# Will this change to a Trainium2 kernel pass its check?

The kernel runs 3 model parts in a row (whispe, codegen350, persimmon) on the 8 cores of one Trainium2 chip. It is written with Tile and Bass and kept as a source tree under src/, which a build step joins into one file. The check builds it, runs it in the instruction-level simulator with the race detector on, and compares the outputs with a reference. The source before the change passes.

## The change

~~~diff
--- a/src/codegen350/tables.py
+++ b/src/codegen350/tables.py
@@ -1,7 +1,7 @@
 from src.common.types import BF
 SEMS = ("tb_tp", "tb_ev", "tb_mm", "tb_out")
 def pe_turn(k):
-    k.pe.wait_ge(k.s["c_ld2"], 16 * 5)
+    k.pe.wait_ge(k.s["c_ld1"], 16 * 6)
     out = k.bank[2][:].bitcast(BF)
     for i, name in enumerate(("cos", "sin")):
         for m in range(4):
--- a/src/common/consts.py
+++ b/src/common/consts.py
@@ -1,48 +1,42 @@
-from src.common.plan import STEP, VECTORS
+from src.common.plan import EARLY, LATE
 from src.common.types import ALU, AX
 NEG = -(2.0 ** 100)
-LOADED = (16 * 5, 16 * 10, 16 * 5)
-BANK = (6, 3, 6)
 SEMS = ("c_pool", "c_ld0", "c_ld1", "c_ld2", "c_cols", "c_vec", "c_sel")
 IDENT, FILLED, SHAPED = 2, 12, 19
 def _row(k, queue, dst, name, sem):
     queue.dma_start(dst, k.ins[name].rearrange("(o n) -> o n", o=1)).then_inc(k.s[sem], 16)
-def _vectors(k, queue, step):
-    for name, parts, cols, first in VECTORS[step]:
-        at = first - STEP[step]
-        _row(k, queue, k.t[f"vrow{step}"][:, 128 * at:128 * (at + parts * cols)], name, f"c_ld{step}")
 def act_early(k):
-    _vectors(k, k.act, 0)
+    for name, _, cols, first in EARLY:
+        _row(k, k.act, k.t["vrow0"][:, 128 * first:128 * (first + cols)], name, "c_ld0")
     _row(k, k.act, k.t["bv"][:], "whispe_b_v", "c_ld0")
-def sp_late(k):
-    _vectors(k, k.sp, 1)
+def sp_rows(k):
     for dst, name in (("bo", "whispe_b_o"), ("bd1", "whispe_b_down"), ("bd2", "codegen350_b_down"), ("bd3", "persimmon_b_down")):
         _row(k, k.sp, k.t[dst][:], name, "c_ld1")
-def sp_third(k):
-    k.sp.wait_ge(k.s["a1_av"], 6)
-    _vectors(k, k.sp, 2)
+def sp_late(k):
+    for name, parts, cols, first in LATE:
+        src = k.ins[name].rearrange("(h p k) -> p h k", h=parts, p=128)
+        at = first - 10
+        dst = k.t["vb"][:, at:at + parts * cols].rearrange("p (h k) -> p h k", h=parts)
+        k.sp.dma_start(dst, src).then_inc(k.s["c_ld2"], 16)
 def sp_angles(k):
     for name in ("cos", "sin"):
-        k.sp.dma_start(k.t[name][:], k.ins["codegen350_" + name].rearrange("(p m) d -> p m d", p=128)).then_inc(k.s["c_ld2"], 16)
-def pe_vector(k, step, i):
-    name, parts, cols, first = VECTORS[step][i]
-    if i == 0:
-        k.pe.wait_ge(k.s[f"c_ld{step}"], LOADED[step])
-    for x in range(parts * cols):
-        h, j, at = x // cols, x % cols, first - STEP[step]
-        row = k.t[f"vrow{step}"][:, 128 * (at + h * cols):128 * (at + h * cols + cols)]
-        mm = k.pe.matmul(k.bank[BANK[step]][:, at + x:at + x + 1], row[:, j::cols], k.t["ones"][0:1, 0:1], start=True, stop=True)
-    if i == len(VECTORS[step]) - 1:
-        mm.then_inc(k.s["c_cols"], 1)
-def pe_columns(k, step):
-    for i in range(len(VECTORS[step])):
-        pe_vector(k, step, i)
-def dve_columns(k, step):
-    bank = k.bank[BANK[step]]
-    k.dve.wait_ge(k.s["c_cols"], step + 1)
-    k.dve.tensor_copy(k.t["vf"][:, STEP[step]:STEP[step + 1]], bank[:, 0:STEP[step + 1] - STEP[step]]).then_inc(k.s["c_vec"], 1)
-    if step == 0:
-        k.dve.tensor_copy(k.t["vb"][:], bank[:, 8:16]).then_inc(k.s["c_vec"], 1)
+        k.sp.dma_start(k.t[name][:], k.ins["codegen350_" + name].rearrange("(p m) d -> p m d", p=128)).then_inc(k.s["c_ld1"], 16)
+def pe_columns(k):
+    k.pe.wait_ge(k.s["c_ld0"], 16 * 5)
+    for name, _, cols, first in EARLY:
+        row = k.t["vrow0"][:, 128 * first:128 * (first + cols)]
+        for j in range(cols):
+            mm = k.pe.matmul(k.bank[6][:, first + j:first + j + 1], row[:, j::cols], k.t["ones"][0:1, 0:1], start=True, stop=True)
+    mm.then_inc(k.s["c_cols"], 1)
+def dve_columns(k):
+    k.dve.wait_ge(k.s["c_cols"], 1)
+    k.dve.tensor_copy(k.t["vf"][:, 0:18], k.bank[6][:, 0:18]).then_inc(k.s["c_vec"], 1)
+    k.dve.tensor_copy(k.t["vb"][:, 0:8], k.bank[6][:, 8:16]).then_inc(k.s["c_vec"], 1)
+def pool_columns(k):
+    k.pool.wait_ge(k.s["c_ld2"], 16 * len(LATE))
+    k.pool.wait_ge(k.s["c_vec"], 2)
+    k.pool.tensor_copy(k.t["vf"][:, 18:98], k.t["vb"][:, 8:88]).then_inc(k.s["c_vec"], 1)
+    k.pool.wait_ge(k.s["c_vec"], 3)
 def pool_ident(k):
     s = k.s["c_pool"]
     k.pool.memset(k.t["ident"][:], 1.0).then_inc(s, 1)
--- a/src/common/plan.py
+++ b/src/common/plan.py
@@ -1,4 +1,4 @@
-from src.common.arena import CONST, END, RING, A, B, Place
+from src.common.arena import CONST, END, RING, B, Place
 from src.common.types import BF, F32, KB
 _C = CONST
 PLACES = {
@@ -6,16 +6,14 @@
     "ones": Place(_C + 256, (128, 128), BF),
     "sel": Place(_C + 512, (128, 176), BF),
     "seltmp": Place(_C + 896, (128, 16, 8), BF),
-    "act0": Place(_C + 3744, (1, 8), F32),
+    "act0": Place(_C + 3808, (1, 8), F32),
     "half": Place(_C + 1152, (128, 8), F32),
     "mask": Place(_C + 1184, (128, 128), BF),
     "maskT": Place(_C + 1440, (128, 128), BF),
     "swap": Place(_C + 1696, (128, 64, 2), BF),
     "spread": Place(_C + 1952, (128, 2, 2, 16, 2), BF),
-    "vb": Place(_C + 2208, (128, 8), BF),
+    "vb": Place(_C + 2208, (128, 88), BF),
     "vrow0": Place(B + 19 * KB, (1, 18 * 128), BF, "start", "norm1"),
-    "vrow1": Place(RING, (1, 40 * 128), BF, "start", "out1"),
-    "vrow2": Place(A + 40 * KB, (1, 40 * 128), BF, "out1", "qkv2"),
     "vf": Place(_C + 2432, (128, 104), F32),
     "bv": Place(_C + 2880, (1, 128), BF),
     "hello": Place(_C + 3456, (2, 8, 16), BF),
@@ -31,12 +29,11 @@
     "stab": Place(_C + 13 * KB, (128, 512), BF),
     "y0": Place(RING + 8 * KB, (96, 1024), BF, "hand2", "end"),
 } | {f"part{i}": Place(RING + 2 * KB * i, (128, 1024), BF, "mlp1", "end") for i in range(4)}
-VECTORS = (
-    (("whispe_g_a", 1, 8, 0), ("whispe_b_a", 1, 8, 8), ("whispe_b_q", 1, 1, 16), ("whispe_b_k", 1, 1, 17)),
-    (("whispe_g_m", 1, 8, 18), ("whispe_b_m", 1, 8, 26), ("whispe_b_up", 1, 4, 34),
-     ("codegen350_g_a", 1, 8, 38), ("codegen350_b_a", 1, 8, 46), ("codegen350_b_up", 1, 4, 54)),
-    (("persimmon_g_m", 2, 8, 58), ("persimmon_b_m", 2, 8, 74), ("persimmon_b_up", 1, 8, 90)),
+EARLY = (("whispe_g_a", 1, 8, 0), ("whispe_b_a", 1, 8, 8), ("whispe_b_q", 1, 1, 16), ("whispe_b_k", 1, 1, 17))
+LATE = (
+    ("whispe_g_m", 1, 8, 18), ("whispe_b_m", 1, 8, 26), ("whispe_b_up", 1, 4, 34),
+    ("codegen350_g_a", 1, 8, 38), ("codegen350_b_a", 1, 8, 46), ("codegen350_b_up", 1, 4, 54),
+    ("persimmon_g_m", 2, 8, 58), ("persimmon_b_m", 2, 8, 74), ("persimmon_b_up", 1, 8, 90),
 )
-STEP = (0, 18, 58, 98)
-COL = {name: first for step in VECTORS for name, _, _, first in step}
+COL = {name: first for name, _, _, first in EARLY + LATE}
 
--- a/src/persimmon/config.py
+++ b/src/persimmon/config.py
@@ -2,9 +2,9 @@
 _UP = tuple((f"wu3{n}", slice(None), "persimmon_w_up", "(s p k) n -> s p k n", dict(s=2, p=128), (n // 2, slice(None), slice(4 * (n % 2), 4 * (n % 2) + 4)), (128, 4, 1024)) for n in range(4))
 _DOWN = tuple((f"wd3{n}", slice(None), "persimmon_w_down", "(p f) n -> p f n", dict(p=128), (slice(None), slice(2 * n, 2 * n + 2)), (128, 2, 2048)) for n in range(4))
 LOADS = (
-    (_UP[0:1], "start", "mlp3", (("mg", 8),)),
-    (_UP[1:2], "start", "mlp3", (("mg", 8),)),
-    (_UP[2:3], "attn1", "mlp3", (("q1_wf", 8), ("q1_fb", 3), ("mg", 8))),
+    (_UP[0:1], "start", "mlp3"),
+    (_UP[1:2], "start", "mlp3"),
+    (_UP[2:3], "attn1", "mlp3", (("q1_wf", 8), ("q1_fb", 3))),
     (_UP[3:4], "mlp1", "mlp3", (("ln_x", 4), ("q2_mm", 3))),
     (_DOWN[0:1], "mlp1", "mlp3", (("ln_x", 4), ("q2_mm", 3))),
     (_DOWN[1:2], "qkv2", "mlp3", (("up", 8),)),
--- a/src/schedule/first.py
+++ b/src/schedule/first.py
@@ -20,15 +20,13 @@
     stream.issue(k, loads, 0)
     for m in (4, 5):
         n1.sp_tokens(k, m)
-    consts.sp_late(k)
     for n in (1, 2, 3, 4):
         stream.issue(k, loads, n)
+    consts.sp_rows(k)
     consts.sp_angles(k)
     o1.sp_own_rows(k)
-    for n in range(5, 8):
-        stream.issue(k, loads, n)
-    consts.sp_third(k)
-    for n in range(8, 15):
+    consts.sp_late(k)
+    for n in range(5, 15):
         stream.issue(k, loads, n)
 def pool(k):
     consts.pool_ident(k)
@@ -41,6 +39,7 @@
     o1.pool_deal(k, 1)
     own.pool_rstd(k, o1.NORM[0])
     own.pool_gather_halves(k, o1.NORM[0], "e20", "hall10")
+    consts.pool_columns(k)
     own.pool_rstd(k, o1.NORM[1])
     k.pool.wait_ge(k.s["r_e20b"], 16)
     own.pool_gather(k, o1.NORM[1], "e21", "hall11")
@@ -60,7 +59,7 @@
     n1.dve_moments(k, 1)
     n1.dve_scale(k, 0)
     n1.dve_moments(k, 2)
-    consts.dve_columns(k, 0)
+    consts.dve_columns(k)
     n1.dve_moments(k, 3)
     n1.lift(k, 1)
     fold.dve(k)
@@ -75,7 +74,6 @@
     a1.dve_blocks(k)
     u0, u1 = o1.NORM
     a1.dve_norm(k, 4)
-    consts.dve_columns(k, 1)
     a1.dve_norm(k, 5)
     own.dve_stats(k, u0)
     own.dve_moments(k, u0)
@@ -88,15 +86,15 @@
     own.dve_scale(k, u1)
     own.dve_lift(k, u1)
     o1.dve_low(k, 1)
-    mlp.dve_gain(k, m1.FFN[1])
     for q in range(4):
         mlp.dve_part(k, q, m1.BANKS[q][1])
+        if q == 1:
+            mlp.dve_gain(k, m1.FFN[1])
     q2.dve_pads(k)
     own.dve_stats(k, HAND2)
     own.dve_moments(k, HAND2)
     own.dve_scale(k, HAND2)
     own.dve_lift(k, HAND2)
-    consts.dve_columns(k, 2)
     mlp.dve_part(k, 4, m1.BANKS[4][1])
     mlp.dve_gain(k, m2.FFN)
     mlp.dve_part(k, 5, m1.BANKS[5][1])
@@ -156,7 +154,7 @@
 def pe(k):
     k.pe.wait_ge(k.s["c_pool"], 12)
     n1.pe_turn(k, 0)
-    consts.pe_columns(k, 0)
+    consts.pe_columns(k)
     for m in (1, 2, 3):
         n1.pe_turn(k, m)
     fold.pe(k)
@@ -179,16 +177,15 @@
     o1.pe_half(k, 0, 1)
     o1.pe_open(k, 1)
     o1.pe_half(k, 1, 0)
-    k.pe.wait_ge(k.s["c_vec"], 3)
     own.pe_turn(k, o1.NORM[0])
     o1.pe_half(k, 1, 1)
     k.pe.wait_ge(k.s["ln_ea"], 1)
     k.pe.wait_ge(k.s["ln_eb"], 1)
     tb.pe_turn(k)
-    warm.pe(k, 4, 3)
+    warm.pe(k, 8, 3)
     tb.pe_spread(k)
     k.pe.wait_ge(k.s["ln_lo"], 2)
-    warm.pe(k, 4, 0)
+    warm.pe(k, 8, 0)
     big, small = m1.FFN
     k.pe.wait_ge(k.s["w3"], 16)
     for tile in range(4):
@@ -219,9 +216,7 @@
     k.pe.wait_ge(k.s["db"], 4)
     warm.pe(k, 4, 6)
     own.pe_turn(k, HAND2)
-    consts.pe_columns(k, 2)
     k.pe.wait_ge(k.s["ge"], 8)
-    k.pe.wait_ge(k.s["c_vec"], 4)
     mlp.pe_down(k, small, 0, m1.BANKS[4])
     k.pe.wait_ge(k.s["da"], 5)
     k.pe.wait_ge(k.s["db"], 5)
--- a/src/whispe/attention.py
+++ b/src/whispe/attention.py
@@ -1,4 +1,3 @@
-from src.common import consts
 from src.common import softmax as sm
 from src.common import warm
 from src.whispe.config import Attn as C
@@ -30,7 +29,6 @@
     k.pe.wait_ge(k.s["a1_mx"], 24)
     for a in range(6):
         sm.pe_logits(k, C, 2, a)
-        consts.pe_vector(k, 1, a)
         warm.pe(k, 1, 2)
 def pe_mix(k, n):
     sm.pe_mix(k, C, n)
--- a/src/whispe/outproj.py
+++ b/src/whispe/outproj.py
@@ -17,6 +17,7 @@
     r = slice(*ROWS[g])
     if g == 0:
         k.pe.wait_ge(k.s["xo"], 48)
+        k.pe.wait_ge(k.s["c_ld1"], 16 * 6)
     else:
         k.pe.wait_ge(k.s["a1_ex"], 18)
     for i in (0, 1):
~~~

## Review

The diff drops the waits for c_vec 3 and 4 on the tensor engine, moves vector loading to sp_late and the copy into vf to pool_columns. Starting from those names in the diff: where in src/ are c_vec, c_ld0 to c_ld2, c_cols, vb, vf, vrow tiles and COL read, written or waited for?

~~~text
$ grep -rnE 'c_vec|c_ld|c_cols|"vb"|"vf"|vrow|COL\b|"mg"|LOADED|STEP|VECTORS' src
src/common/mlp.py:4:SEMS = ("mg", "up", "ge", "dn", "da", "db")
src/common/mlp.py:18:    hall, vf = k.t[f.hall], k.t["vf"]
src/common/mlp.py:19:    k.dve.wait_ge(k.s["c_vec"], 3)
src/common/mlp.py:25:        k.dve.tensor_scalar(part, part, g, b, ALU.mult, ALU.add).then_inc(k.s["mg"], 1)
src/common/mlp.py:31:            k.pe.wait_ge(k.s["mg"], 8 * f.u + c + 1)
src/common/mlp.py:37:    k.act.wait_ge(k.s["c_vec"], 3)
src/common/mlp.py:43:    k.act.activation(dst, src, ACT.Gelu_apprx_tanh, bias=k.t["vf"][:, f.b_up + tile:f.b_up + tile + 1]).then_inc(k.s["ge"], 1)
src/common/consts.py:1:from src.common.plan import STEP, VECTORS
src/common/consts.py:4:LOADED = (16 * 5, 16 * 10, 16 * 5)
src/common/consts.py:6:SEMS = ("c_pool", "c_ld0", "c_ld1", "c_ld2", "c_cols", "c_vec", "c_sel")
src/common/consts.py:11:    for name, parts, cols, first in VECTORS[step]:
src/common/consts.py:12:        at = first - STEP[step]
src/common/consts.py:13:        _row(k, queue, k.t[f"vrow{step}"][:, 128 * at:128 * (at + parts * cols)], name, f"c_ld{step}")
src/common/consts.py:16:    _row(k, k.act, k.t["bv"][:], "whispe_b_v", "c_ld0")
src/common/consts.py:20:        _row(k, k.sp, k.t[dst][:], name, "c_ld1")
src/common/consts.py:26:        k.sp.dma_start(k.t[name][:], k.ins["codegen350_" + name].rearrange("(p m) d -> p m d", p=128)).then_inc(k.s["c_ld2"], 16)
src/common/consts.py:28:    name, parts, cols, first = VECTORS[step][i]
src/common/consts.py:30:        k.pe.wait_ge(k.s[f"c_ld{step}"], LOADED[step])
src/common/consts.py:32:        h, j, at = x // cols, x % cols, first - STEP[step]
src/common/consts.py:33:        row = k.t[f"vrow{step}"][:, 128 * (at + h * cols):128 * (at + h * cols + cols)]
src/common/consts.py:35:    if i == len(VECTORS[step]) - 1:
src/common/consts.py:36:        mm.then_inc(k.s["c_cols"], 1)
src/common/consts.py:38:    for i in range(len(VECTORS[step])):
src/common/consts.py:42:    k.dve.wait_ge(k.s["c_cols"], step + 1)
src/common/consts.py:43:    k.dve.tensor_copy(k.t["vf"][:, STEP[step]:STEP[step + 1]], bank[:, 0:STEP[step + 1] - STEP[step]]).then_inc(k.s["c_vec"], 1)
src/common/consts.py:45:        k.dve.tensor_copy(k.t["vb"][:], bank[:, 8:16]).then_inc(k.s["c_vec"], 1)
src/common/plan.py:15:    "vb": Place(_C + 2208, (128, 8), BF),
src/common/plan.py:16:    "vrow0": Place(B + 19 * KB, (1, 18 * 128), BF, "start", "norm1"),
src/common/plan.py:17:    "vrow1": Place(RING, (1, 40 * 128), BF, "start", "out1"),
src/common/plan.py:18:    "vrow2": Place(A + 40 * KB, (1, 40 * 128), BF, "out1", "qkv2"),
src/common/plan.py:19:    "vf": Place(_C + 2432, (128, 104), F32),
src/common/plan.py:34:VECTORS = (
src/common/plan.py:40:STEP = (0, 18, 58, 98)
src/common/plan.py:41:COL = {name: first for step in VECTORS for name, _, _, first in step}
src/whispe/mlp.py:2:from src.common.plan import COL
src/whispe/mlp.py:4:_VEC = (COL["whispe_g_m"], COL["whispe_b_m"], "wu1", COL["whispe_b_up"])
src/whispe/fold.py:1:from src.common.plan import COL
src/whispe/fold.py:5:    g = COL["whispe_g_a"]
src/whispe/fold.py:7:    k.dve.wait_ge(k.s["c_vec"], 2)
src/whispe/fold.py:9:        k.dve.tensor_scalar_mul(k.t["wf1"][:, :, c], k.t["wqkv1"][:, :, c], k.t["vf"][:, g + c:g + c + 1]).then_inc(k.s["q1_wf"], 1)
(71 lines in all)
~~~

The grep printed part of the list (71 lines in all): src/common/mlp.py lines 19 and 37 wait for c_vec 3 on k.dve and k.act, and src/whispe/fold.py line 7 for 2. The diff moves act0 by 64 bytes and widens vb: what places stand in src/common/plan.py around both, and what other tiles border them?

~~~text
$ cat -n src/common/plan.py | sed -n '1,42p'
1	from src.common.arena import CONST, END, RING, A, B, Place
2	from src.common.types import BF, F32, KB
3	_C = CONST
4	PLACES = {
5	    "ident": Place(_C, (128, 128), BF),
6	    "ones": Place(_C + 256, (128, 128), BF),
7	    "sel": Place(_C + 512, (128, 176), BF),
8	    "seltmp": Place(_C + 896, (128, 16, 8), BF),
9	    "act0": Place(_C + 3744, (1, 8), F32),
10	    "half": Place(_C + 1152, (128, 8), F32),
11	    "mask": Place(_C + 1184, (128, 128), BF),
12	    "maskT": Place(_C + 1440, (128, 128), BF),
13	    "swap": Place(_C + 1696, (128, 64, 2), BF),
14	    "spread": Place(_C + 1952, (128, 2, 2, 16, 2), BF),
15	    "vb": Place(_C + 2208, (128, 8), BF),
16	    "vrow0": Place(B + 19 * KB, (1, 18 * 128), BF, "start", "norm1"),
17	    "vrow1": Place(RING, (1, 40 * 128), BF, "start", "out1"),
18	    "vrow2": Place(A + 40 * KB, (1, 40 * 128), BF, "out1", "qkv2"),
19	    "vf": Place(_C + 2432, (128, 104), F32),
20	    "bv": Place(_C + 2880, (1, 128), BF),
21	    "hello": Place(_C + 3456, (2, 8, 16), BF),
22	    "cos": Place(_C + 3136, (128, 4, 16), BF),
23	    "sin": Place(_C + 3264, (128, 4, 16), BF),
24	    "bo": Place(_C + 4 * KB, (1, 1024), BF),
25	    "bd1": Place(END - 4 * KB, (1, 1024), BF),
26	    "bd2": Place(END - 2 * KB, (1, 1024), BF),
27	    "bd3": Place(_C + 6 * KB, (1, 2048), BF),
28	    "cosT": Place(_C + 10 * KB, (32, 512), BF),
29	    "sinT": Place(_C + 11 * KB, (32, 512), BF),
30	    "ctab": Place(_C + 12 * KB, (128, 512), BF),
31	    "stab": Place(_C + 13 * KB, (128, 512), BF),
32	    "y0": Place(RING + 8 * KB, (96, 1024), BF, "hand2", "end"),
33	} | {f"part{i}": Place(RING + 2 * KB * i, (128, 1024), BF, "mlp1", "end") for i in range(4)}
34	VECTORS = (
35	    (("whispe_g_a", 1, 8, 0), ("whispe_b_a", 1, 8, 8), ("whispe_b_q", 1, 1, 16), ("whispe_b_k", 1, 1, 17)),
36	    (("whispe_g_m", 1, 8, 18), ("whispe_b_m", 1, 8, 26), ("whispe_b_up", 1, 4, 34),
37	     ("codegen350_g_a", 1, 8, 38), ("codegen350_b_a", 1, 8, 46), ("codegen350_b_up", 1, 4, 54)),
38	    (("persimmon_g_m", 2, 8, 58), ("persimmon_b_m", 2, 8, 74), ("persimmon_b_up", 1, 8, 90)),
39	)
40	STEP = (0, 18, 58, 98)
41	COL = {name: first for step in VECTORS for name, _, _, first in step}
~~~

The lines place act0 at _C + 3744, hello at _C + 3456, vb at _C + 2208 and vf at _C + 2432. Following the widened vb and moved act0: which other lines of src/ use vb, c_ld1, c_ld2, act0 or place a tile relative to CONST?

~~~text
$ grep -rnE '\"vb\"|act0|c_ld[12]|CONST|sp_late|sp_angles|sp_third|\"(bo|bd1|bd2|bd3|bv)\"|^BASE|^(END|RING|A|B)\b' src
src/bringup/l1.py:33:    bv = row(k, "whispe_b_v", 128, "bv")
src/bringup/l1.py:49:    bo = row(k, "whispe_b_o", 1024, "bo")
src/common/arena.py:3:CONST, RING, WEIGHTS, A, B, END = 0, 14 * KB, 24 * KB, 104 * KB, 156 * KB, 204 * KB
src/common/consts.py:6:SEMS = ("c_pool", "c_ld0", "c_ld1", "c_ld2", "c_cols", "c_vec", "c_sel")
src/common/consts.py:16:    _row(k, k.act, k.t["bv"][:], "whispe_b_v", "c_ld0")
src/common/consts.py:17:def sp_late(k):
src/common/consts.py:19:    for dst, name in (("bo", "whispe_b_o"), ("bd1", "whispe_b_down"), ("bd2", "codegen350_b_down"), ("bd3", "persimmon_b_down")):
src/common/consts.py:20:        _row(k, k.sp, k.t[dst][:], name, "c_ld1")
src/common/consts.py:21:def sp_third(k):
src/common/consts.py:24:def sp_angles(k):
src/common/consts.py:26:        k.sp.dma_start(k.t[name][:], k.ins["codegen350_" + name].rearrange("(p m) d -> p m d", p=128)).then_inc(k.s["c_ld2"], 16)
src/common/consts.py:45:        k.dve.tensor_copy(k.t["vb"][:], bank[:, 8:16]).then_inc(k.s["c_vec"], 1)
src/common/plan.py:1:from src.common.arena import CONST, END, RING, A, B, Place
src/common/plan.py:3:_C = CONST
src/common/plan.py:9:    "act0": Place(_C + 3744, (1, 8), F32),
src/common/plan.py:15:    "vb": Place(_C + 2208, (128, 8), BF),
src/common/plan.py:20:    "bv": Place(_C + 2880, (1, 128), BF),
src/common/plan.py:24:    "bo": Place(_C + 4 * KB, (1, 1024), BF),
src/common/plan.py:25:    "bd1": Place(END - 4 * KB, (1, 1024), BF),
src/common/plan.py:26:    "bd2": Place(END - 2 * KB, (1, 1024), BF),
src/common/plan.py:27:    "bd3": Place(_C + 6 * KB, (1, 2048), BF),
src/common/sems.py:1:RING = tuple(f"w{i}" for i in range(10))
src/common/softmax.py:109:    k.act.activation(k.t["act0"][0:1, 0:1], k.t["half"][0:1, 0:1], ACT.Exp)
src/whispe/fold.py:16:            k.pe.matmul(bank[:, i:i + 1], w[:, i, c], k.t["vb"][:, c:c + 1], start=c == 0, stop=c == 7)
src/whispe/fold.py:17:    k.pe.matmul(bank[0:1, 128:256], k.t["ones"][0:1, 0:1], k.t["bv"][:], start=True, stop=False)
src/whispe/fold.py:19:        mm = k.pe.matmul(bank[0:1, 128:256], k.t["vb"][:, c:c + 1], w[:, 2, c], start=False, stop=c == 7)
src/whispe/outproj.py:24:        k.pe.matmul(out, k.t["ones"][0:1, 0:OWN[g]], k.t["bo"][:, cols], start=True, stop=False)
src/whispe/finish.py:10:        k.pe.matmul(out, k.t["ones"][0:1, 0:OWN[g]], k.t["bd1"][:, cols], start=True, stop=False)
src/persimmon/finish.py:9:        k.pe.matmul(out, k.t["ones"][0:1, 0:32], k.t["bd3"][:, cols], start=True, stop=False)
src/schedule/first.py:23:    consts.sp_late(k)
src/schedule/first.py:26:    consts.sp_angles(k)
src/schedule/first.py:30:    consts.sp_third(k)
src/codegen350/tables.py:4:    k.pe.wait_ge(k.s["c_ld2"], 16 * 5)
src/codegen350/finish.py:10:        k.pe.matmul(out, k.t["ones"][0:1, 0:32], k.t["bd2"][:, cols], start=True, stop=False)
~~~

The placement in plan.py shows the constants area; the order of queues and engines is set in part in src/schedule/first.py, whose hunks the diff edits. What stands ahead of sp_rows, sp_late and pool_columns on their engines, and which dve and act calls follow?

~~~text
$ cat -n src/schedule/first.py | sed -n '1,80p'
1	from src.codegen350 import attention as a2
2	from src.codegen350 import finish as f2
3	from src.codegen350 import mlp as m2
4	from src.codegen350 import qkv as q2
5	from src.codegen350 import tables as tb
6	from src.common import consts, exchange, mlp, stream, warm
7	from src.common import ownnorm as own
8	from src.common import softmax as sm
9	from src.schedule.common import HAND2, end
10	from src.whispe import attention as a1
11	from src.whispe import finish as f1
12	from src.whispe import fold
13	from src.whispe import mlp as m1
14	from src.whispe import norm_in as n1
15	from src.whispe import outproj as o1
16	from src.whispe import qkv as q1
17	def sp(k, loads):
18	    for m in (0, 1, 2, 3):
19	        n1.sp_tokens(k, m)
20	    stream.issue(k, loads, 0)
21	    for m in (4, 5):
22	        n1.sp_tokens(k, m)
23	    consts.sp_late(k)
24	    for n in (1, 2, 3, 4):
25	        stream.issue(k, loads, n)
26	    consts.sp_angles(k)
27	    o1.sp_own_rows(k)
28	    for n in range(5, 8):
29	        stream.issue(k, loads, n)
30	    consts.sp_third(k)
31	    for n in range(8, 15):
32	        stream.issue(k, loads, n)
33	def pool(k):
34	    consts.pool_ident(k)
35	    consts.pool_fill(k)
36	    exchange.hello(k)
37	    for m in range(6):
38	        n1.pool_rstd(k, m)
39	    consts.pool_shape(k)
40	    o1.pool_deal(k, 0)
41	    o1.pool_deal(k, 1)
42	    own.pool_rstd(k, o1.NORM[0])
43	    own.pool_gather_halves(k, o1.NORM[0], "e20", "hall10")
44	    own.pool_rstd(k, o1.NORM[1])
45	    k.pool.wait_ge(k.s["r_e20b"], 16)
46	    own.pool_gather(k, o1.NORM[1], "e21", "hall11")
47	    for q in range(4):
48	        mlp.pool_part(k, q, f"e3{q}", f"land1{q}")
49	    own.pool_rstd(k, HAND2)
50	    own.pool_gather_halves(k, HAND2, "e4", "hall2")
51	    k.pool.wait_ge(k.s["r_e4b"], 16)
52	    for q in (4, 5):
53	        mlp.pool_part(k, q, f"e3{q}", f"land1{q}")
54	    f1.pool_collect(k, 0)
55	    for q in (6, 7):
56	        mlp.pool_part(k, q, f"e5{m2.PIECES[q][0]}", f"land2{m2.PIECES[q][0]}")
57	def dve(k):
58	    q1.dve_pads(k)
59	    n1.dve_moments(k, 0)
60	    n1.dve_moments(k, 1)
61	    n1.dve_scale(k, 0)
62	    n1.dve_moments(k, 2)
63	    consts.dve_columns(k, 0)
64	    n1.dve_moments(k, 3)
65	    n1.lift(k, 1)
66	    fold.dve(k)
67	    n1.dve_moments(k, 4)
68	    n1.lift(k, 3)
69	    n1.dve_moments(k, 5)
70	    n1.dve_scale(k, 5)
71	    n1.lift(k, 5)
72	    q1.dve_values(k, 0)
73	    consts.dve_sel(k)
74	    q1.dve_values(k, 1)
75	    a1.dve_blocks(k)
76	    u0, u1 = o1.NORM
77	    a1.dve_norm(k, 4)
78	    consts.dve_columns(k, 1)
79	    a1.dve_norm(k, 5)
80	    own.dve_stats(k, u0)
~~~

Regarding the questions on vb and CONST, vb is read in src/whispe/fold.py lines 16 and 19 with columns c, and only plan.py takes CONST by name. Hazards named: load gates losing mg, missing PE waits for c_vec, shared semaphores w0 to w9. What do stream.issue and each LOADS list define?

~~~text
$ grep -rnE . src/common/stream.py
1:from typing import NamedTuple
2:from src.common.arena import SLOT, SLOTS, WEIGHTS, Place
3:from src.common.types import BF
4:class Load(NamedTuple):
5:    parts: tuple
6:    first: str
7:    last: str
8:    credit: tuple = ()
9:def places(loads):
10:    out = {}
11:    for n, load in enumerate(loads):
12:        at = WEIGHTS + SLOT * (n % SLOTS)
13:        for name, *_, shape in load.parts:
14:            if name not in out:
15:                out[name] = Place(at, shape, BF, load.first, load.last)
16:                at += out[name].bytes
17:        assert at <= WEIGHTS + SLOT * (n % SLOTS + 1), n
18:    return out
19:def issue(k, loads, n):
20:    load = loads[n]
21:    for name, value in load.credit:
22:        k.sp.wait_ge(k.s[name], value)
23:    for name, to, source, pattern, sizes, cut, _ in load.parts:
24:        view = k.ins[source].rearrange(pattern, **sizes)
25:        k.sp.dma_start(k.t[name][to], view[cut]).then_inc(k.s[f"w{n % SLOTS}"], 16)
~~~

The schedule shows stream.issue on the sp queue for loads 0 to 14; the diff removes the sp_third call that stands between loads 7 and 8. The LOADS of the whispe layer bear on which load shares a semaphore: what places and gates do those loads have in src/whispe/config.py?

~~~text
$ cat -n src/whispe/config.py | sed -n '1,60p'
1	T, BLOCKS = 768, 3
2	TILES = 6
3	GROUPS = ((0, 4), (4, 6))
4	ON_DVE = (0, 5)
5	LIFT_DVE = (1, 3, 5)
6	OWN = (64, 32)
7	ROWS = ((0, 64), (64, 96))
8	_ALL = slice(None)
9	_QKV = tuple(("wqkv1", (_ALL, i), f"whispe_w_{n}", "(p k) n -> p k n", dict(p=128), (), (128, 3, 8, 128)) for i, n in enumerate("qkv"))
10	_WO = tuple((f"wo1{h}", _ALL, "whispe_w_o", "(r p) n -> p r n", dict(p=128), (_ALL, slice(4 * h, 4 * h + 4)), (128, 4, 1024)) for h in (0, 1))
11	LOADS = (
12	    (_QKV, "start", "qkv1"),
13	    (_WO[:1], "start", "out1"),
14	    (_WO[1:], "start", "out1"),
15	    ((("wu1", _ALL, "whispe_w_up", "(p k) n -> p k n", dict(p=128), (), (128, 8, 512)),), "start", "hand2"),
16	    ((("wd1", _ALL, "whispe_w_down", "(p f) n -> p f n", dict(p=128), (), (128, 4, 1024)),), "start", "hand2"),
17	)
18	class Attn:
19	    p, layer, causal = "a1", "1", False
20	    tiles = (0, 1, 2, 3, 4, 5)
21	    blocks = (0, 1, 2)
22	    parts = 2
23	    lift_on_dve = False
24	    sbanks, lbanks, mbank, tbank = (0, 1, 2, 3), (4, 5), 6, 7
25	    pieces = (((0, 0, 512), (1, 0, 512), (0, 512, 768), (1, 512, 768)),) * 6
26	    runs = tuple((h, tuple((kt, 256 * kt, 0, 256, False) for kt in (2 * a, 2 * a + 1))) for h in (0, 1) for a in (0, 1, 2))
27	    runs = (runs,) * 3
28	    keys = ((0, 1, 2, 3, 4, 5),) * 6
29	    @staticmethod
30	    def column(n, kt):
31	        return 256 * kt + 128 * (n % 2)
32	    @staticmethod
33	    def lifted(k, n):
34	        j, u = n // 2, n % 2
35	        g, at = (0, 32 * j) if j < 2 else (1, 0)
36	        return k.t[f"mixT1{g}"][:, 4 * u:4 * u + 4, at:at + 32], "p (c i) -> p c i", dict(c=4)
~~~

Whispe LOADS fill indices 0 to 4, and stream.py line 25 shares w{n % SLOTS} between loads, with credits waited on k.sp. The dropped c_vec 3 and 4 waits and the dve_gain moved behind part 1 depend on tensor-engine order: what order do the PE hunks of first.py set?

~~~text
$ cat -n src/schedule/first.py | sed -n '74,152p'
74	    q1.dve_values(k, 1)
75	    a1.dve_blocks(k)
76	    u0, u1 = o1.NORM
77	    a1.dve_norm(k, 4)
78	    consts.dve_columns(k, 1)
79	    a1.dve_norm(k, 5)
80	    own.dve_stats(k, u0)
81	    own.dve_moments(k, u0)
82	    own.dve_scale(k, u0)
83	    own.dve_lift(k, u0)
84	    o1.dve_low(k, 0)
85	    own.dve_stats(k, u1)
86	    own.dve_moments(k, u1)
87	    mlp.dve_gain(k, m1.FFN[0])
88	    own.dve_scale(k, u1)
89	    own.dve_lift(k, u1)
90	    o1.dve_low(k, 1)
91	    mlp.dve_gain(k, m1.FFN[1])
92	    for q in range(4):
93	        mlp.dve_part(k, q, m1.BANKS[q][1])
94	    q2.dve_pads(k)
95	    own.dve_stats(k, HAND2)
96	    own.dve_moments(k, HAND2)
97	    own.dve_scale(k, HAND2)
98	    own.dve_lift(k, HAND2)
99	    consts.dve_columns(k, 2)
100	    mlp.dve_part(k, 4, m1.BANKS[4][1])
101	    mlp.dve_gain(k, m2.FFN)
102	    mlp.dve_part(k, 5, m1.BANKS[5][1])
103	    for n in (0, 1):
104	        q2.dve_products(k, n)
105	    q2.dve_values(k)
106	    a2.dve(k)
107	    for q in (6, 7):
108	        mlp.dve_part(k, q, m2.PIECES[q][1][1])
109	def act(k):
110	    consts.act_early(k)
111	    n1.act_scale(k, 1)
112	    n1.lift(k, 0)
113	    n1.act_scale(k, 2)
114	    n1.act_scale(k, 3)
115	    n1.lift(k, 2)
116	    fold.act(k)
117	    n1.act_scale(k, 4)
118	    n1.lift(k, 4)
119	    q1.act_evacuate(k, 0)
120	    q1.act_evacuate(k, 1)
121	    a1.act_blocks(k)
122	    u0, u1 = o1.NORM
123	    a1.act_lift(k, 4)
124	    a1.act_lift(k, 5)
125	    own.act_keep(k, u0)
126	    own.act_scale(k, u0)
127	    own.act_lift(k, u0)
128	    for i in (0, 1):
129	        tb.act_turned(k, i)
130	    own.act_keep(k, u1)
131	    tb.act_tables(k)
132	    own.act_scale(k, u1)
133	    own.act_lift(k, u1)
134	    for tile in range(4):
135	        mlp.act_gelu(k, m1.FFN[0], tile)
136	    for q in range(4):
137	        mlp.act_part(k, q, m1.BANKS[q][0])
138	    for tile in (0, 1):
139	        mlp.act_gelu(k, m1.FFN[1], tile)
140	    own.act_keep(k, HAND2)
141	    own.act_scale(k, HAND2)
142	    own.act_lift(k, HAND2)
143	    for tile in (2, 3):
144	        mlp.act_gelu(k, m1.FFN[1], tile)
145	    for q in (4, 5):
146	        mlp.act_part(k, q, m1.BANKS[q][0])
147	    q2.act_values(k)
148	    for n in (0, 1):
149	        q2.act_turned(k, n)
150	    sm.act_preload(k)
151	    a2.act(k)
152	    for tile in range(4):
~~~

Lines 76 to 104 put dve_columns 1 between a1.dve_norm 4 and 5, so c_vec 3 on the tensor engine also ordered dve_norm 4, and c_vec 4 followed own.dve_lift of HAND2. What stands around those dropped waits in the tensor-engine list, and does pe_up of FFN[1] precede part 1?

~~~text
$ cat -n src/schedule/first.py | sed -n '152,231p'
152	    for tile in range(4):
153	        mlp.act_gelu(k, m2.FFN, tile)
154	    for q in (6, 7):
155	        mlp.act_part(k, q, m2.PIECES[q][1][0])
156	def pe(k):
157	    k.pe.wait_ge(k.s["c_pool"], 12)
158	    n1.pe_turn(k, 0)
159	    consts.pe_columns(k, 0)
160	    for m in (1, 2, 3):
161	        n1.pe_turn(k, m)
162	    fold.pe(k)
163	    q1.pe(k, 0)
164	    n1.pe_turn(k, 4)
165	    n1.pe_turn(k, 5)
166	    q1.pe_values(k, 0)
167	    q1.pe(k, 1)
168	    q1.pe_values(k, 1)
169	    k.pe.wait_ge(k.s["q1_ev"], 8)
170	    k.pe.wait_ge(k.s["q1_pad"], 5)
171	    a1.pe_blocks(k)
172	    a1.pe_logits(k)
173	    o1.pe_open(k, 0)
174	    a1.pe_mix(k, 4)
175	    a1.pe_turn(k, 4)
176	    o1.pe_half(k, 0, 0)
177	    a1.pe_mix(k, 5)
178	    a1.pe_turn(k, 5)
179	    o1.pe_half(k, 0, 1)
180	    o1.pe_open(k, 1)
181	    o1.pe_half(k, 1, 0)
182	    k.pe.wait_ge(k.s["c_vec"], 3)
183	    own.pe_turn(k, o1.NORM[0])
184	    o1.pe_half(k, 1, 1)
185	    k.pe.wait_ge(k.s["ln_ea"], 1)
186	    k.pe.wait_ge(k.s["ln_eb"], 1)
187	    tb.pe_turn(k)
188	    warm.pe(k, 4, 3)
189	    tb.pe_spread(k)
190	    k.pe.wait_ge(k.s["ln_lo"], 2)
191	    warm.pe(k, 4, 0)
192	    big, small = m1.FFN
193	    k.pe.wait_ge(k.s["w3"], 16)
194	    for tile in range(4):
195	        if tile == 2:
196	            k.pe.wait_ge(k.s["tb_out"], 2)
197	        mlp.pe_up(k, big, tile, 0)
198	    k.pe.wait_ge(k.s["a1_mn"], 6)
199	    k.pe.wait_ge(k.s["a1_lf"], 6)
200	    own.pe_turn(k, o1.NORM[1])
201	    for tile in range(4):
202	        mlp.pe_up(k, big, tile, 1)
203	    k.pe.wait_ge(k.s["w4"], 16)
204	    k.pe.wait_ge(k.s["ln_lo"], 4)
205	    k.pe.wait_ge(k.s["ln_ea"], 2)
206	    k.pe.wait_ge(k.s["ln_eb"], 2)
207	    for q in range(4):
208	        if q >= 2:
209	            k.pe.wait_ge(k.s["da"], q - 1)
210	            k.pe.wait_ge(k.s["db"], q - 1)
211	        mlp.pe_down(k, big, q, m1.BANKS[q], first=q == 0)
212	    f1.pe_residual(k, 0)
213	    for tile in (0, 1):
214	        mlp.pe_up(k, small, tile)
215	    f1.pe_sum(k, 0)
216	    for tile in (2, 3):
217	        mlp.pe_up(k, small, tile)
218	    k.pe.wait_ge(k.s["da"], 4)
219	    k.pe.wait_ge(k.s["db"], 4)
220	    warm.pe(k, 4, 6)
221	    own.pe_turn(k, HAND2)
222	    consts.pe_columns(k, 2)
223	    k.pe.wait_ge(k.s["ge"], 8)
224	    k.pe.wait_ge(k.s["c_vec"], 4)
225	    mlp.pe_down(k, small, 0, m1.BANKS[4])
226	    k.pe.wait_ge(k.s["da"], 5)
227	    k.pe.wait_ge(k.s["db"], 5)
228	    mlp.pe_down(k, small, 1, m1.BANKS[5])
229	    k.pe.wait_ge(k.s["w5"], 64)
230	    for half in (0, 1):
231	        q2.pe(k, half)
~~~

Part 0 and 1 pe_down (line 211) precede pe_up of small (line 214), so the moved gain does not wait in a circle there. Lines 182 and 224 stand before own.pe_turn of NORM[0] and pe_down of small. What banks does own.pe_turn write, who lifts them, and what does it wait for?

~~~text
$ cat -n src/common/ownnorm.py | sed -n '1,78p'
1	from typing import NamedTuple
2	from src.common.exchange import gather
3	from src.common.types import ACT, ALU, BF, EPS
4	SEMS = ("ln_x", "ln_st", "ln_ag", "ln_ve", "ln_pw", "ln_hi", "ln_nb", "ln_na", "ln_nc", "ln_tp", "ln_ea", "ln_eb", "ln_lo")
5	class Own(NamedTuple):
6	    u: int
7	    rows: tuple
8	    x: tuple
9	    turned: tuple
10	    keep: str
11	    own: str
12	    scratch: str
13	    @property
14	    def r(self):
15	        return slice(*self.rows)
16	def dve_stats(k, o):
17	    st = k.t[o.scratch + "_st"]
18	    k.dve.wait_ge(k.s["ln_x"], 2 * o.u + 1)
19	    k.dve.bn_stats(st[o.r, 0:6], k.bank[o.x[0]][o.r, :])
20	    k.dve.wait_ge(k.s["ln_x"], 2 * o.u + 2)
21	    k.dve.bn_stats(st[o.r, 6:12], k.bank[o.x[1]][o.r, :]).then_inc(k.s["ln_st"], 1)
22	def dve_moments(k, o):
23	    mv, ve = k.t[o.scratch + "_mv"], k.t[o.scratch + "_ve"]
24	    k.dve.wait_ge(k.s["ln_st"], o.u + 1)
25	    k.dve.bn_aggr(mv[o.r], k.t[o.scratch + "_st"][o.r]).then_inc(k.s["ln_ag"], 1)
26	    k.dve.wait_ge(k.s["ln_ag"], o.u + 1)
27	    k.dve.tensor_scalar_add(ve[o.r, 0:1], mv[o.r, 1:2], EPS).then_inc(k.s["ln_ve"], 1)
28	def pool_rstd(k, o):
29	    k.pool.wait_ge(k.s["ln_ve"], o.u + 1)
30	    rs, ve = k.t[o.scratch + "_rs"], k.t[o.scratch + "_ve"]
31	    k.pool.tensor_tensor(rs[o.r, 0:1], ve[o.r, 0:1], k.t["half"][o.r, 0:1], ALU.pow).then_inc(k.s["ln_pw"], 1)
32	def act_keep(k, o):
33	    k.act.wait_ge(k.s["ln_st"], o.u + 1)
34	    for i in (0, 1):
35	        k.act.copy(k.t[o.keep][o.r, 512 * i:512 * i + 512], k.bank[o.x[i]][o.r, :]).then_inc(k.s["ln_hi"], 1)
36	def dve_scale(k, o):
37	    mv, rs, nb = (k.t[o.scratch + x] for x in ("_mv", "_rs", "_nb"))
38	    k.dve.wait_ge(k.s["ln_pw"], o.u + 1)
39	    k.dve.tensor_scalar(nb[o.r, 0:1], mv[o.r, 0:1], rs[o.r, 0:1], -1.0, ALU.mult, ALU.mult).then_inc(k.s["ln_nb"], 1)
40	    k.dve.wait_ge(k.s["ln_hi"], 2 * o.u + 1)
41	    k.dve.tensor_scalar(k.t[o.scratch + "_n"][o.r, 0:512], k.bank[o.x[0]][o.r, :], mv[o.r, 0:1], rs[o.r, 0:1], ALU.subtract, ALU.mult).then_inc(k.s["ln_na"], 1)
42	def act_scale(k, o):
43	    if o.u:
44	        k.act.wait_ge(k.s["ln_tp"], 2 * o.u)
45	    k.act.wait_ge(k.s["ln_nb"], o.u + 1)
46	    rs, nb = k.t[o.scratch + "_rs"], k.t[o.scratch + "_nb"]
47	    k.act.activation(k.t[o.scratch + "_n"][o.r, 512:1024], k.bank[o.x[1]][o.r, :], ACT.Identity, bias=nb[o.r, 0:1], scale=rs[o.r, 0:1]).then_inc(k.s["ln_nc"], 1)
48	def pe_turn(k, o):
49	    k.pe.wait_ge(k.s["ln_na"], o.u + 1)
50	    k.pe.wait_ge(k.s["ln_nc"], o.u + 1)
51	    n, ng = k.t[o.scratch + "_n"], o.rows[1] - o.rows[0]
52	    for c in range(8):
53	        out = k.bank[o.turned[c // 4]][:].bitcast(BF)[:, ng * (c % 4):ng * (c % 4) + ng]
54	        tp = k.pe.transpose(out, n[o.r, c::8], k.t["ident"][o.r, o.r])
55	        if c % 4 == 3:
56	            tp.then_inc(k.s["ln_tp"], 1)
57	def act_lift(k, o):
58	    ng = o.rows[1] - o.rows[0]
59	    k.act.wait_ge(k.s["ln_tp"], 2 * o.u + 1)
60	    src = k.bank[o.turned[0]][:].bitcast(BF)[:, 0:4 * ng].rearrange("p (c t) -> p c t", c=4)
61	    k.act.copy(k.t[o.own][:, 0:4], src).then_inc(k.s["ln_ea"], 1)
62	def dve_lift(k, o):
63	    ng = o.rows[1] - o.rows[0]
64	    k.dve.wait_ge(k.s["ln_tp"], 2 * o.u + 2)
65	    src = k.bank[o.turned[1]][:].bitcast(BF)[:, 0:4 * ng].rearrange("p (c t) -> p c t", c=4)
66	    k.dve.tensor_copy(k.t[o.own][:, 4:8], src).then_inc(k.s["ln_eb"], 1)
67	def pool_gather(k, o, name, hall):
68	    k.pool.wait_ge(k.s["ln_ea"], o.u + 1)
69	    k.pool.wait_ge(k.s["ln_eb"], o.u + 1)
70	    gather(k, name, k.t[hall][:].rearrange("p r c t -> p r (c t)"), k.t[o.own][:].rearrange("p c t -> p (c t)"))
71	def pool_gather_halves(k, o, name, hall):
72	    n = 4 * (o.rows[1] - o.rows[0])
73	    dst, src = k.t[hall][:].rearrange("p r c t -> p r (c t)"), k.t[o.own][:].rearrange("p c t -> p (c t)")
74	    for half, lifted in enumerate(("ln_ea", "ln_eb")):
75	        k.pool.wait_ge(k.s[lifted], o.u + 1)
76	        gather(k, name + "ab"[half], dst[:, :, n * half:n * half + n], src[:, n * half:n * half + n])
~~~

pe_turn waits for ln_na (line 49), which k.dve raises in dve_scale behind dve_norm 4, so the dropped c_vec 3 keeps cover; turned banks are lifted by act and dve. Does the turned bank of HAND2 meet BANKS[4], who else reads wqkv1 or w0 against load 10, and what gates own rows?

~~~text
$ grep -rnE 'wqkv1|"w0"|q1_wf|q1_fb|HAND2 =|BANKS =|NORM =|Own\(|"xo"|def sp_own_rows|overlap|Wraps|"vf"\]|"lb"|"db", |"a1_av"' src
src/bringup/l1.py:50:    xo = k.big.tile([96, 1024], BF, name="xo")
src/common/mlp.py:18:    hall, vf = k.t[f.hall], k.t["vf"]
src/common/mlp.py:43:    k.act.activation(dst, src, ACT.Gelu_apprx_tanh, bias=k.t["vf"][:, f.b_up + tile:f.b_up + tile + 1]).then_inc(k.s["ge"], 1)
src/common/consts.py:22:    k.sp.wait_ge(k.s["a1_av"], 6)
src/common/consts.py:43:    k.dve.tensor_copy(k.t["vf"][:, STEP[step]:STEP[step + 1]], bank[:, 0:STEP[step + 1] - STEP[step]]).then_inc(k.s["c_vec"], 1)
src/common/ownnorm.py:5:class Own(NamedTuple):
src/whispe/config.py:9:_QKV = tuple(("wqkv1", (_ALL, i), f"whispe_w_{n}", "(p k) n -> p k n", dict(p=128), (), (128, 3, 8, 128)) for i, n in enumerate("qkv"))
src/whispe/mlp.py:9:BANKS = ((4, 5), (6, 7), (4, 5), (6, 7), (6, 7), (6, 7))
src/whispe/plan.py:32:        "xo": Place(_b + 3 * KB, (96, 1024), BF, "start", "out1"),
src/whispe/fold.py:3:SEMS = ("q1_wf", "q1_fs", "q1_fb")
src/whispe/fold.py:6:    k.dve.wait_ge(k.s["w0"], 48)
src/whispe/fold.py:9:        k.dve.tensor_scalar_mul(k.t["wf1"][:, :, c], k.t["wqkv1"][:, :, c], k.t["vf"][:, g + c:g + c + 1]).then_inc(k.s["q1_wf"], 1)
src/whispe/fold.py:11:    w, bank = k.t["wqkv1"], k.bank[7]
src/whispe/fold.py:12:    k.pe.wait_ge(k.s["w0"], 48)
src/whispe/fold.py:22:    vf, bank = k.t["vf"], k.bank[7]
src/whispe/fold.py:27:        k.act.activation(k.t["qb1"][:, i:i + 1], bank[:, i:i + 1], ACT.Identity, bias=vf[:, b:b + 1]).then_inc(k.s["q1_fb"], 1)
src/whispe/fold.py:28:    k.act.copy(k.t["vb1"][:], bank[0:1, 128:256]).then_inc(k.s["q1_fb"], 1)
src/whispe/outproj.py:6:SEMS = ("xo",)
src/whispe/outproj.py:8:NORM = tuple(Own(g, ROWS[g], (4 * g, 4 * g + 1), (4 * g + 2, 4 * g + 3), "x1h", f"own1{g}", "ln") for g in (0, 1))
src/whispe/outproj.py:9:def sp_own_rows(k):
src/whispe/outproj.py:12:        k.sp.dma_start(k.t["xo"][32 * j:32 * j + 32], k.ins["whispe_x"][bass.ds(pid * 32 + 256 * j, 32), :]).then_inc(k.s["xo"], 16)
src/whispe/outproj.py:19:        k.pe.wait_ge(k.s["xo"], 48)
src/whispe/outproj.py:25:        k.pe.matmul(out, k.t["ident"][0:r.stop, r], k.t["xo"][0:r.stop, cols], start=False, stop=False)
src/whispe/finish.py:5:BANKS = ((2, 3), (6, 7))
src/whispe/qkv.py:17:                k.pe.wait_ge(k.s["q1_wf"], c + 1)
src/whispe/qkv.py:24:        k.pe.wait_ge(k.s["q1_fb"], 3)
src/whispe/qkv.py:34:        k.act.wait_ge(k.s["q1_fb"], 3)
src/persimmon/config.py:7:    (_UP[2:3], "attn1", "mlp3", (("q1_wf", 8), ("q1_fb", 3), ("mg", 8))),
src/persimmon/up.py:4:BANKS = (6, 7, 4, 5)
src/persimmon/up.py:8:    vf, g, b = k.t["vf"], COL["persimmon_g_m"], COL["persimmon_b_m"]
src/persimmon/up.py:37:    k.act.activation(k.t[f"rl{tile % 2}"][:], k.bank[BANKS[tile % 4]][:, 0:256], ACT.Relu, bias=k.t["vf"][:, b:b + 1]).then_inc(k.s["u3_rl"], 1)
src/persimmon/up.py:42:    k.dve.scalar_tensor_tensor(out, k.bank[BANKS[tile % 4]][:, 0:256], k.t["vf"][:, b:b + 1], k.t[f"rl{tile % 2}"][:], ALU.add, ALU.mult).then_inc(k.s["u3_sq"], 1)
src/schedule/common.py:21:HAND2 = ownnorm.Own(2, (0, 64), f1.BANKS[0], (4, 5), "y0", "own2", "ln")
src/schedule/ends.py:17:    done |= {(k.s["w8"], 16): [t["wu30"][:]], (k.s["w9"], 16): [t["wu31"][:]], (k.s["w0"], 64): [t["wu32"][:]], (k.s["w1"], 32): [t["wu33"][:]]}
src/codegen350/finish.py:5:HAND3 = Own(3, (0, 32), (0, 1), (2, 3), "y11", "own3", "lm")
src/codegen350/finish.py:6:BANKS = ((4, 5), (0, 1))
~~~

HAND2 turns into banks (4, 5) while BANKS[4] and BANKS[5] are (6, 7), and wqkv1 is named in config.py and fold.py alone; outproj.py line 19 has k.pe wait for xo 48, and no k.sp wait ahead of the own rows was shown. Which k.sp waits exist, who raises q1_fs, da and db, and which places or assertions bear on act0 and vb?

~~~text
$ grep -rnE 'Place\((_c|[0-9])|k\.sp\.wait_ge|q1_fs|assert |"d[ab]"|"a1_(sm|nm|rc|mn|ex|rs|lg)"' src
src/common/arena.py:24:        assert p.offset % 32 == 0 and p.offset + p.bytes <= END, (name, p.offset, p.bytes)
src/common/arena.py:29:            assert apart, f"{name} and {other} share bytes in one stage"
src/common/stream.py:17:        assert at <= WEIGHTS + SLOT * (n % SLOTS + 1), n
src/common/stream.py:22:        k.sp.wait_ge(k.s[name], value)
src/common/mlp.py:4:SEMS = ("mg", "up", "ge", "dn", "da", "db")
src/common/mlp.py:59:    k.act.copy(k.t[f"part{q % 4}"][:, 0:512], k.bank[bank][:]).then_inc(k.s["da"], 1)
src/common/mlp.py:64:    k.dve.tensor_copy(k.t[f"part{q % 4}"][:, 512:1024], k.bank[bank][:]).then_inc(k.s["db"], 1)
src/common/mlp.py:66:    k.pool.wait_ge(k.s["da"], q + 1)
src/common/mlp.py:67:    k.pool.wait_ge(k.s["db"], q + 1)
src/common/consts.py:22:    k.sp.wait_ge(k.s["a1_av"], 6)
src/common/sems.py:5:        assert name not in k.s, name
src/common/sems.py:8:        assert name not in k.s, name
src/whispe/plan.py:24:        "a1_nm": Place(_a + 51 * KB + 512, (128, 6, 2), BF, "attn1", "attn1"),
src/whispe/plan.py:25:        "a1_rc": Place(_a + 51 * KB + 544, (128, 6, 2), F32, "attn1", "attn1"),
src/whispe/fold.py:3:SEMS = ("q1_wf", "q1_fs", "q1_fb")
src/whispe/fold.py:20:    mm.then_inc(k.s["q1_fs"], 1)
src/whispe/fold.py:23:    k.act.wait_ge(k.s["q1_fs"], 1)
src/whispe/outproj.py:21:        k.pe.wait_ge(k.s["a1_ex"], 18)
src/persimmon/down.py:10:        k.pe.wait_ge(k.s["da"], q - 1)
src/persimmon/down.py:11:        k.pe.wait_ge(k.s["db"], q - 1)
src/schedule/first.py:198:    k.pe.wait_ge(k.s["a1_mn"], 6)
src/schedule/first.py:209:            k.pe.wait_ge(k.s["da"], q - 1)
src/schedule/first.py:210:            k.pe.wait_ge(k.s["db"], q - 1)
src/schedule/first.py:218:    k.pe.wait_ge(k.s["da"], 4)
src/schedule/first.py:219:    k.pe.wait_ge(k.s["db"], 4)
src/schedule/first.py:226:    k.pe.wait_ge(k.s["da"], 5)
src/schedule/first.py:227:    k.pe.wait_ge(k.s["db"], 5)
src/schedule/first.py:241:    k.pe.wait_ge(k.s["da"], 6)
src/schedule/first.py:242:    k.pe.wait_ge(k.s["db"], 6)
src/schedule/second.py:44:    k.pe.wait_ge(k.s["da"], 10)
src/schedule/second.py:45:    k.pe.wait_ge(k.s["db"], 10)
src/build.py:87:            assert isinstance(n.ctx, ast.Load) and n.lineno == n.end_lineno, f"{at}: not supported"
src/codegen350/mlp.py:11:        k.pe.wait_ge(k.s["da"], q - 1)
src/codegen350/mlp.py:12:        k.pe.wait_ge(k.s["db"], q - 1)
~~~

Open from the first cut list: does another line wait for c_vec 4 or c_cols, and what guards dve_norm 5?

~~~text
$ grep -rnE 'c_vec|c_cols|def dve_norm|dve\.wait_ge\(k\.s\[("a1_|f")|a1_nm|a1_rc|a1_m[nx]' src
src/common/mlp.py:19:    k.dve.wait_ge(k.s["c_vec"], 3)
src/common/mlp.py:37:    k.act.wait_ge(k.s["c_vec"], 3)
src/common/mlp.py:63:        k.dve.wait_ge(k.s[f"p{q % 4}"], 16)
src/common/consts.py:6:SEMS = ("c_pool", "c_ld0", "c_ld1", "c_ld2", "c_cols", "c_vec", "c_sel")
src/common/consts.py:36:        mm.then_inc(k.s["c_cols"], 1)
src/common/consts.py:42:    k.dve.wait_ge(k.s["c_cols"], step + 1)
src/common/consts.py:43:    k.dve.tensor_copy(k.t["vf"][:, STEP[step]:STEP[step + 1]], bank[:, 0:STEP[step + 1] - STEP[step]]).then_inc(k.s["c_vec"], 1)
src/common/consts.py:45:        k.dve.tensor_copy(k.t["vb"][:], bank[:, 8:16]).then_inc(k.s["c_vec"], 1)
src/common/softmax.py:89:def dve_norm(k, c, n):
src/whispe/norm_in.py:11:    k.dve.wait_ge(k.s[f"x{m}"], 16)
src/whispe/plan.py:23:        "a1_mx": Place(_a + 51 * KB + 416, (128, 6, 2, 2), F32, "attn1", "attn1"),
src/whispe/plan.py:24:        "a1_nm": Place(_a + 51 * KB + 512, (128, 6, 2), BF, "attn1", "attn1"),
src/whispe/plan.py:25:        "a1_rc": Place(_a + 51 * KB + 544, (128, 6, 2), F32, "attn1", "attn1"),
src/whispe/fold.py:7:    k.dve.wait_ge(k.s["c_vec"], 2)
src/whispe/fold.py:13:    k.pe.wait_ge(k.s["c_vec"], 2)
src/whispe/fold.py:24:    k.act.wait_ge(k.s["c_vec"], 2)
src/whispe/attention.py:30:    k.pe.wait_ge(k.s["a1_mx"], 24)
src/whispe/attention.py:47:def dve_norm(k, n):
src/schedule/first.py:182:    k.pe.wait_ge(k.s["c_vec"], 3)
src/schedule/first.py:198:    k.pe.wait_ge(k.s["a1_mn"], 6)
src/schedule/first.py:224:    k.pe.wait_ge(k.s["c_vec"], 4)
~~~

The grep showed c_vec waits for 2 in fold.py, for 3 in mlp.py, and 3 and 4 in first.py alone, so no waiter of 4 remains; the guard of dve_norm 5 itself was not shown. This asks whether the weighed result holds.

## Verdict

1. The change loads LATE vectors straight into vb; k.pool copies them to vf. The tensor engine loses its c_vec 3 and 4 waits, and loads lose mg 8.
2. Memory: vb ends at 2208 + 88*2 = 2384, below vf at 2432; act0 at 3808 + 32 = 3840 lies below bo at 4096. arena.py line 29 asserts separation.
3. Counts: nine LATE transfers meet c_ld2 144; four rows plus two angles meet c_ld1 96. DVE raises c_vec to 2 before k.pool makes 3; mlp.py lines 19 and 37 wait for 3. The waits for 4 are gone.
4. c_vec 3 lost: pe_turn waits for ln_na, raised by DVE behind dve_norm 4 and 5; pe_open(1) waits for a1_ex 18.
5. c_vec 4 lost: HAND2 turns into (4, 5), BANKS[4] and BANKS[5] are (6, 7); db 5 follows the lift.
6. Load 10 overwrites wqkv1: q1_wf 8 covers the DVE reads, q1_fb 3 the tensor reads through q1_fs. Both w0 waits precede them, so its increment cannot meet them. ends.py line 17 confirms slots 8, 9, 0.
7. Blocking: k.sp issues sp_late before load 5; pe_down parts 0 and 1 precede pe_up of small.
8. Open: the waits inside dve_norm 5, which lost c_cols 2, were not read; likely its own. Heaviest risk is load 10, closed by step 6.

Forecast: passes.

## The check

~~~text
tile_stack_whispe_codegen350_persimmon.py: 39 modules, 1696 lines
Relative error of output 0 in the simulator: 3.503e-03
Relative error of output 1 in the simulator: 4.930e-03
Relative error of output 2 in the simulator: 5.715e-03
1 passed
~~~

## What the pass rests on

The run passed, and the diff's nine LATE transfers reach k.pool through c_ld2 in pool_columns alone. Starting from that semaphore in the changed src/: which lines now raise or wait for c_ld2, c_ld1 and c_vec, so that a single guard of vb columns 8 to 88 can be picked?

~~~text
$ grep -rnE 'c_ld2|c_ld1|c_vec|"vb"' src
src/common/mlp.py:19:    k.dve.wait_ge(k.s["c_vec"], 3)
src/common/mlp.py:37:    k.act.wait_ge(k.s["c_vec"], 3)
src/common/consts.py:4:SEMS = ("c_pool", "c_ld0", "c_ld1", "c_ld2", "c_cols", "c_vec", "c_sel")
src/common/consts.py:14:        _row(k, k.sp, k.t[dst][:], name, "c_ld1")
src/common/consts.py:19:        dst = k.t["vb"][:, at:at + parts * cols].rearrange("p (h k) -> p h k", h=parts)
src/common/consts.py:20:        k.sp.dma_start(dst, src).then_inc(k.s["c_ld2"], 16)
src/common/consts.py:23:        k.sp.dma_start(k.t[name][:], k.ins["codegen350_" + name].rearrange("(p m) d -> p m d", p=128)).then_inc(k.s["c_ld1"], 16)
src/common/consts.py:33:    k.dve.tensor_copy(k.t["vf"][:, 0:18], k.bank[6][:, 0:18]).then_inc(k.s["c_vec"], 1)
src/common/consts.py:34:    k.dve.tensor_copy(k.t["vb"][:, 0:8], k.bank[6][:, 8:16]).then_inc(k.s["c_vec"], 1)
src/common/consts.py:36:    k.pool.wait_ge(k.s["c_ld2"], 16 * len(LATE))
src/common/consts.py:37:    k.pool.wait_ge(k.s["c_vec"], 2)
src/common/consts.py:38:    k.pool.tensor_copy(k.t["vf"][:, 18:98], k.t["vb"][:, 8:88]).then_inc(k.s["c_vec"], 1)
src/common/consts.py:39:    k.pool.wait_ge(k.s["c_vec"], 3)
src/common/plan.py:15:    "vb": Place(_C + 2208, (128, 88), BF),
src/whispe/fold.py:7:    k.dve.wait_ge(k.s["c_vec"], 2)
src/whispe/fold.py:13:    k.pe.wait_ge(k.s["c_vec"], 2)
src/whispe/fold.py:16:            k.pe.matmul(bank[:, i:i + 1], w[:, i, c], k.t["vb"][:, c:c + 1], start=c == 0, stop=c == 7)
src/whispe/fold.py:19:        mm = k.pe.matmul(bank[0:1, 128:256], k.t["vb"][:, c:c + 1], w[:, 2, c], start=False, stop=c == 7)
src/whispe/fold.py:24:    k.act.wait_ge(k.s["c_vec"], 2)
src/whispe/outproj.py:20:        k.pe.wait_ge(k.s["c_ld1"], 16 * 6)
src/codegen350/tables.py:4:    k.pe.wait_ge(k.s["c_ld1"], 16 * 6)
~~~

The list answers the question: c_ld2 is raised in consts.py line 20 and waited for in line 36 alone, ahead of the copy in line 38 that reads vb columns 8 to 88. Does the kernel fail once that one wait is taken away?

The wait for c_ld2 in src/common/consts.py line 36 orders the nine LATE transfers, issued by k.sp in line 20, before k.pool reads vb columns 8 to 88 in line 38. The c_vec wait in line 37 covers the DVE copies in lines 33 and 34, which do not touch these columns. Without line 36 the transfers' writes and the pool read of the same bytes likely have no order, so the race detector should report a data race on vb, even if the bytes arrive early enough to be right.

~~~diff
--- a/src/common/consts.py
+++ b/src/common/consts.py
@@ -33,7 +33,6 @@
     k.dve.tensor_copy(k.t["vf"][:, 0:18], k.bank[6][:, 0:18]).then_inc(k.s["c_vec"], 1)
     k.dve.tensor_copy(k.t["vb"][:, 0:8], k.bank[6][:, 8:16]).then_inc(k.s["c_vec"], 1)
 def pool_columns(k):
-    k.pool.wait_ge(k.s["c_ld2"], 16 * len(LATE))
     k.pool.wait_ge(k.s["c_vec"], 2)
     k.pool.tensor_copy(k.t["vf"][:, 18:98], k.t["vb"][:, 8:88]).then_inc(k.s["c_vec"], 1)
     k.pool.wait_ge(k.s["c_vec"], 3)
~~~

Data race: the race detector likely raises RaceCondition on vb between a LATE transfer written from the sp queue and the tensor_copy of k.pool in pool_columns.

~~~text
tile_stack_whispe_codegen350_persimmon.py: 39 modules, 1695 lines
E   concourse.bass_interp.WorkerRaceCondition: Worker process crashed during simulation: 1 (exit code 1), 2 (exit code 1), 3 (exit code 1), 4 (exit code 1), 5 (exit code 1), 6 (exit code 1), 7 (exit code 1), 8 (exit code 1)
E   Worker 1 raised bass_rust.RaceCondition: Single-core race (core 0)
E   READ(timed_kernel/vb_104) without proper synchronization with prior op WRITE(timed_kernel/vb_104) that updates c_ld2 to 16, but this READ only waited on c_ld2 >= 0. The prior op is SDMA packets on HWDGE queue of SP (qSPDynamicHW) engines 0,1,2,3,4,5,6,7,8,9,10,11,12,13,14,15 (#22 on engine 0).
E   Prior Instruction I-268 :  SP DMACopy out=[dt.bfloat16@timed_kernel/vb_104_set+8:[[88, 128], [1, 8]]] in=[dt.bfloat16@whispe_g_m_set:[[8, 128], [1, 8]]] queue=qSPDynamicHW mode=Copy oob_is_err=True cce_op=AluOpType.bypass single_packet=False ant_dge_precooked=True  update:S[c_ld2]+=16 layer=timed_kernel
E   Current Instruction I-369 :  PL TensorCopy wait:S[c_vec]>=2 out=[dt.float32@timed_kernel/vf_106_set+18:[[104, 128], [1, 80]]] in=[dt.bfloat16@timed_kernel/vb_104_set+8:[[88, 128], [1, 80]]]  update:S[c_vec]++1 layer=timed_kernel
E   Prior WRITE AP: PhysicalAccessPattern(ap=[[88, 128], [1, 8]], offset=8, dtype=dt.bfloat16, dynamic_ap_info=None, memref='timed_kernel/vb_104', memsetref='timed_kernel/vb_104_set', shape_register=None, bass_ap=None)
E   Current READ AP: PhysicalAccessPattern(ap=[[88, 128], [1, 80]], offset=8, dtype=dt.bfloat16, dynamic_ap_info=None, memref='timed_kernel/vb_104', memsetref='timed_kernel/vb_104_set', shape_register=None, bass_ap=None)
E   Shadow view of prior WRITE:407
E   Shadow view of current READ:715
E   Prior Instruction Traceback:
E     File "test_sim_stack_whispe_codegen350_persimmon.py", line 1161, in test_tile_stack_whispe_codegen350_persimmon
E       _rtest()
E     File "test_sim_stack_whispe_codegen350_persimmon.py", line 867, in test_tile_stack_whispe_codegen350_persimmon
E       _ret = tile_stack_whispe_codegen350_persimmon_kernel(tc, ins, outs)
E     File "src/main.py:38, in tile_stack_whispe_codegen350_persimmon_kernel
E       schedule_first__emit(k, loads)
E     File "src/schedule/first.py:261, in schedule_first__emit
E       schedule_first__sp(k, loads)
E     File "src/schedule/first.py:28, in schedule_first__sp
E       common_consts__sp_late(k)
E     File "src/common/consts.py:20, in common_consts__sp_late
E       k.sp.dma_start(dst, src).then_inc(k.s["c_ld2"], 16)
E   Current Instruction Traceback:
E     File "test_sim_stack_whispe_codegen350_persimmon.py", line 1161, in test_tile_stack_whispe_codegen350_persimmon
E       _rtest()
E     File "test_sim_stack_whispe_codegen350_persimmon.py", line 867, in test_tile_stack_whispe_codegen350_persimmon
E       _ret = tile_stack_whispe_codegen350_persimmon_kernel(tc, ins, outs)
E     File "src/main.py:38, in tile_stack_whispe_codegen350_persimmon_kernel
E       schedule_first__emit(k, loads)
E     File "src/schedule/first.py:262, in schedule_first__emit
E       schedule_first__pool(k)
E     File "src/schedule/first.py:42, in schedule_first__pool
E       common_consts__pool_columns(k)
E     File "src/common/consts.py:37, in common_consts__pool_columns
E       k.pool.tensor_copy(k.t["vf"][:, 18:98], k.t["vb"][:, 8:88]).then_inc(k.s["c_vec"], 1)
E   caused by RuntimeError: in instruction I-369: OpDebugInfo(OpDebugInfoData { op_name: None, tensorizer_id: None, filename: Some("tile_stack_whispe_codegen350_persimmon.py"), lineno: Some(730), bass_funcname: Some("common_consts__pool_columns"), kernel_name: Some("test_tile_stack_whispe_codegen350_persimmon:timed_kernel"), 
E   (The other workers' errors are in this exception's `raised`, and on stderr.)
1 failed
~~~

## Why

In the changed src/common/consts.py, nine LATE transfers on the sp queue write vb columns 8 to 88, each raising c_ld2 by 16. pool_columns waits for 16 * len(LATE) on c_ld2 before k.pool copies those columns into vf. The changed kernel passed with that wait. Without it, the race detector raised RaceCondition between the whispe_g_m transfer and the TensorCopy, whose remaining wait, c_vec >= 2, counts the DVE copies into vf columns 0 to 18 and vb columns 0 to 8. The runs do not isolate the other dropped waits, among them c_vec 3 and 4, mg 8 and a1_av 6.

The pattern: vector loads read behind a wait for the full count of the semaphore they raise held before and after the change, while a wait counting only other writes failed.

Read before the verdict: src/common/plan.py:1-42, src/schedule/first.py:1-80, src/whispe/config.py:1-60, src/schedule/first.py:74-152, src/schedule/first.py:152-231, src/common/ownnorm.py:1-78.
